# Will this change to a Trainium2 kernel pass its check?

The kernel runs 3 model parts in a row (dcn, ernie, nllbd) on the 8 cores of one Trainium2 chip. It is written with Tile and Bass and kept as a source tree under src/, which a build step joins into one file. The check builds it, runs it in the instruction-level simulator with the race detector on, and compares the outputs with a reference. The source before the change passes.

## The change

~~~diff
--- a/src/common/exchange.py
+++ b/src/common/exchange.py
@@ -31,6 +31,11 @@
         each = ENGINES // len(pairs)
         plan = lambda rank: [(rank ^ 1, dst, src, each) for dst, src in pairs]
         self._full(plan, [d for d, _ in pairs], late)
+    def die(self, landing, source, late=3000):
+        slot = self.free.pop(0)
+        plan = lambda rank: [(rank ^ q, landing[:, q - 1], source(q), 5) for q in (1, 2, 3)]
+        self._send(slot, plan)
+        self.c.wait_inc(slot, 15, acquire=[landing], expected_ns=late)
     def gather_half(self, dst, src, late=3000):
         plan = lambda rank: [(2 * p + rank % 2, dst(rank // 2), src, 4) for p in range(4)]
         self._full(plan, [dst(p) for p in range(4)], late)
--- a/src/common/norms.py
+++ b/src/common/norms.py
@@ -3,6 +3,7 @@
 ACT = mybir.ActivationFunctionType
 TABLES = "natural_log_exp_and_others"
 def rstd(k, out, var, eps, scale=1.0):
+    k.nc.scalar.preload_act_table_set(TABLES)
     k.nc.scalar.activation(out, var, ACT.Ln, bias=k.eps[eps][: out.shape[0], :], scale=scale)
     k.nc.scalar.activation(out, out, ACT.Exp, scale=-0.5)
 def column_sums(k, bank, parts, width):
--- a/src/common/softmax.py
+++ b/src/common/softmax.py
@@ -2,7 +2,7 @@
 ALU = mybir.AluOpType
 ACT = mybir.ActivationFunctionType
 AX = mybir.AxisListType
-def rows(k, scores, out, cols, parts, scale, scaler=None):
+def rows(k, scores, out, cols, parts, scale):
     nc, n = k.nc, len(scores)
     top, total, inv = (cols[:, i : i + 1] for i in range(3))
     for i, s in enumerate(scores):
@@ -16,5 +16,5 @@
         nc.vector.tensor_tensor(total, parts[:, 1, 0:1], parts[:, 1, 1:2], op=ALU.add)
     nc.vector.reciprocal(inv, total if n > 1 else parts[:, 1, 0:1])
     for o in out:
-        (scaler or nc.vector).tensor_scalar(o, o, inv, None, op0=ALU.mult)
+        nc.vector.tensor_scalar(o, o, inv, None, op0=ALU.mult)
 
--- a/src/common/stream.py
+++ b/src/common/stream.py
@@ -1,13 +1,15 @@
+import math
 from concourse import mybir
 from src.common.spmd import span
-SLOT = 8 * 1024
+SLOT = 4 * 1024
 def fetch(tc, engine, sem, moves, tiles):
     with tc.tile_critical(done={(sem, 16 * len(moves)): tiles}):
         for dst, src in moves:
             engine.dma_start(out=dst, in_=src).then_inc(sem, 16)
 class Load:
-    def __init__(self, name, shape, parts, slots=1):
-        self.name, self.shape, self.parts, self.slots = name, shape, parts, slots
+    def __init__(self, name, shape, parts):
+        self.name, self.shape, self.parts = name, shape, parts
+        self.slots = -(-2 * math.prod(shape) // SLOT)
 class Stream:
     def __init__(self, tc, pool, base, slots, engine):
         self.tc, self.pool, self.base, self.n, self.engine = tc, pool, base, slots, engine
--- a/src/dcn/out.py
+++ b/src/dcn/out.py
@@ -10,10 +10,11 @@
         t = k.new(f"dcn.out{i}")
         k.nc.scalar.copy(t[:], pt[:n].rearrange("p m f -> p (m f)"))
         tiles.append(t)
+        yield 0.8
     def pieces(rank):
         cols = slice(rank % 2 * c.HALF, (rank % 2 + 1) * c.HALF)
         return [
             (c.rows_of(k.y0, tile, cols), t[:], share) for t, tile, share in zip(tiles, c.row_tiles(rank // 2), (4, 6, 6))
         ]
-    return k.exchange.to_rank0(pieces)
+    k.done0 = k.exchange.to_rank0(pieces)
 
--- a/src/dcn/plan.py
+++ b/src/dcn/plan.py
@@ -43,6 +43,6 @@
         return Load("dcn." + n, shape, rows_own_first(core, w[n], c.HALF, full))
     def d1(i):
         return Load(f"dcn.d1.{i}", shape, rows_own_first(core, w["d1"], c.HALF, slice(i * c.HALF, (i + 1) * c.HALF)))
-    d2 = Load("dcn.d2", (4 * c.KT, c.HALF), rows_own_first(core, w["d2"], 2 * c.HALF, full), slots=2)
+    d2 = Load("dcn.d2", (4 * c.KT, c.HALF), rows_own_first(core, w["d2"], 2 * c.HALF, full))
     return [square("c0"), d1(0), square("c1"), d1(1), square("c2"), d2, square("d3")]
 
--- a/src/ernie/attention.py
+++ b/src/ernie/attention.py
@@ -44,7 +44,7 @@
     def weights(self, s, turn, ps):
         p = self.p[:, turn % 3]
         out = [p[:, 4 * i : 4 * i + x.shape[1] // 128].rearrange("p t n -> p (t n)") for i, x in enumerate(ps)]
-        softmax.rows(self.k, ps, out, self.k["ernie.st"][:, s], self.k["ernie.tops"][:, s], c.SCALE, self.k.nc.gpsimd)
+        softmax.rows(self.k, ps, out, self.k["ernie.st"][:, s], self.k["ernie.tops"][:, s], c.SCALE)
         return p
     def mix(self, s, turn, p):
         k, nc, tiles = self.k, self.k.nc, s // 2 + 1
@@ -53,11 +53,11 @@
         for t in range(tiles):
             nc.tensor.transpose(pt[:, t, :], p[:, t, :], k.ident[:])
         flipped = self.pt[:, turn % 2, :tiles]
-        (nc.scalar.copy if turn % 2 else nc.vector.tensor_copy)(flipped, pt[:, :tiles])
+        nc.scalar.copy(flipped, pt[:, :tiles])
         out = k.arena.bank(mixed[turn % len(mixed)], (128, 128), F32, name="mix")
         for t in range(tiles):
             nc.tensor.matmul(out[:], lhsT=k["ernie.v"][:, t, :], rhs=flipped[:, t, :], start=t == 0, stop=t == tiles - 1)
         at = s * c.ROWS - self.part.first
         mo = self.mo[:, :, at : at + c.ROWS]
-        (nc.vector.tensor_copy if turn % 2 else nc.scalar.copy)(mo, out[:].rearrange("p (h n) -> p h n", n=c.ROWS))
+        nc.vector.tensor_copy(mo, out[:].rearrange("p (h n) -> p h n", n=c.ROWS))
 
--- a/src/ernie/config.py
+++ b/src/ernie/config.py
@@ -10,7 +10,7 @@
 UNITS = TOK // ROWS
 KEYS = 32
 KEY_TILES = TOK // KEYS
-HIDDEN = 1536
+HIDDEN = 768
 MT = HIDDEN // 128
 SCALE = 0.088388348
 EPS = 1e-6
@@ -26,15 +26,18 @@
     def span(self):
         return slice(self.first, self.first + self.n)
     @property
+    def matmul(self):
+        return self.n / 1900 + 0.002
+    @property
     def units(self):
         return list(reversed(range(self.first // ROWS, (self.first + self.n) // ROWS)))
-EARLY = Part("early", 0, 48, 6, (48,))
-LATE = Part("late", 48, 144, 3, (72, 72))
+EARLY = Part("early", 0, 48, 3, (48,))
+LATE = Part("late", 48, 144, 1, (72, 72))
 def shards():
-    cols = (None, "hbm")
-    out = {f"ernie_w_{n}": cols for n in ("q", "k", "v", "o", "gate", "up")}
-    out["ernie_w_down"] = ("hbm", None)
-    return out
+    die = ("core_b", "hbm")
+    out = {f"ernie_w_{n}": (None, "hbm") for n in ("q", "k", "v", "o")}
+    out |= {f"ernie_w_{n}": (None, die) for n in ("gate", "up")}
+    return out | {"ernie_w_down": (die, None)}
 def rows_of(view, first, n, at):
     return view.rearrange("(n s) f -> n s f", s=STRIDE)[first : first + n, at, :].rearrange("n o f -> n (o f)")
 
--- a/src/ernie/mlp.py
+++ b/src/ernie/mlp.py
@@ -4,66 +4,44 @@
 from src.ernie import config as c
 ALU = mybir.AluOpType
 ACT = mybir.ActivationFunctionType
-class Group:
-    def __init__(self, k, part, first, banks):
-        self.k, self.part, self.first, self.banks = k, part, first, banks
-    def open(self):
-        n = self.part.group
-        self.acc = [Accumulators(self.k, [b], 512 // n, n, used=self.part.n) for b in self.banks]
-    def project(self, half):
-        k = self.k
-        gx = k[self.part.name + ".gx"][:, half * c.KT : (half + 1) * c.KT]
-        for name, acc in zip(("gate", "up"), self.acc):
-            for m in range(self.part.group):
-                chunk, column = divmod(self.first + m, 4)
-                w = k.stream.get(f"ernie.{name}.{chunk}")
-                how = dict(column=column - m, first=half == 0, last=half == 1)
-                project(k, acc, [m], [(w, half * c.KT, gx, c.KT)], **how)
-    def finish(self):
-        k, nc, part = self.k, self.k.nc, self.part
-        n, act = part.group, k[part.name + ".act"]
-        gate, value = (a.tiles[0][:, :, : part.n] for a in self.acc)
-        r = norms.over(k[part.name + ".r"][:], n)
-        g, s, u = (act[:, i] for i in range(3))
-        nc.vector.tensor_tensor(g, gate, r, op=ALU.mult)
-        nc.scalar.activation(s, g, ACT.Silu)
-        nc.vector.tensor_tensor(u, value, r, op=ALU.mult)
-        nc.vector.tensor_tensor(k[part.name + ".hid"][:, self.first : self.first + n, :], s, u, op=ALU.mult)
-def up(k, part, pairs, heads, ready):
-    for n in ("act", "hid"):
-        k.new(f"{part.name}.{n}")
-    groups = [Group(k, part, s, pairs[i % len(pairs)]) for i, s in enumerate(range(0, c.MT, part.group))]
-    cost = part.group * c.KT * 2 * (part.n / 1900 + 0.002)
-    for g in groups[:heads]:
-        g.open()
-        g.project(0)
-        yield cost
-    ready()
-    yield 0.5
-    for i, g in enumerate(groups):
-        if i >= heads:
-            g.open()
-            g.project(0)
-            yield cost
-        g.project(1)
-        g.finish()
-        yield cost
+def up(k, part, pairs):
+    name, n, width = part.name, part.group, 2 * part.n
+    hid, act, gx = k.new(name + ".hid"), k.new(name + ".act"), k[name + ".gx"][:].rearrange("p b a n -> p b (a n)")
+    weights = [k.stream.get("ernie." + w) for w in ("gate", "up")]
+    for turn, first in enumerate(range(0, c.MT, n)):
+        accs = [Accumulators(k, [b], 512 // n, n, used=width) for b in pairs[turn % len(pairs)]]
+        for acc, w in zip(accs, weights):
+            project(k, acc, range(n), [(w, 0, gx, 2 * c.KT)], column=first)
+            yield n * 2 * c.KT * 2 * part.matmul
+        gate, value = (a.tiles[0][:, :, :width] for a in accs)
+        _join(k, gate, value, norms.over(k[name + ".r"][:], n), act[:, turn % 2], hid[:, first : first + n, :])
+        yield 0.3
+def _join(k, gate, value, r, work, out):
+    g, s, u = (work[:, i] for i in range(3))
+    k.nc.vector.tensor_tensor(g, gate, r, op=ALU.mult)
+    k.nc.scalar.activation(s, g, ACT.Silu)
+    k.nc.vector.tensor_tensor(u, value, r, op=ALU.mult)
+    k.nc.vector.tensor_tensor(out, s, u, op=ALU.mult)
 def down(k, part, banks):
-    nc, name = k.nc, part.name
-    w, hid = [k.stream.get(f"ernie.down.{i}") for i in range(3)], k[name + ".hid"]
-    send, out, x = k.new(name + ".part"), k.new(name + ".yo"), k[name + ".x1"]
-    for own in (0, 1):
-        acc = Accumulators(k, banks[own], 512 // (c.KT // len(banks[own])), c.KT, used=part.n)
-        parts = [(w[i], 0, hid[:, 4 * i : 4 * i + 4, :], 4) for i in range(3)]
+    nc, name, n = k.nc, part.name, part.n
+    w, hid = k.stream.get("ernie.down"), k[name + ".hid"]
+    send, out, x, pp = k.new(name + ".part"), k.new(name + ".yo"), k[name + ".x1"], k[name + ".pp"]
+    for half in (1, 0):
+        use = banks[1 - half]
+        acc = Accumulators(k, use, 512 // (c.KT // len(use)), c.KT, used=2 * n)
         for m in range(c.KT):
-            project(k, acc, [m], parts, column=0 if own else c.KT)
-            yield c.MT * (part.n / 1900 + 0.002)
+            project(k, acc, [m], [(w, 0, hid, c.MT)], column=half * c.KT)
+            yield c.MT * 2 * part.matmul
         for m in range(c.KT):
-            if own:
-                nc.vector.tensor_tensor(x[:, m, :], acc(m), x[:, m, :], op=ALU.add)
+            both = acc(m).rearrange("p (a n) -> p a n", a=2)
+            if half:
+                nc.scalar.copy(send[:, 0:3:2, m, :], both)
             else:
-                nc.scalar.copy(send[:, m, :], acc(m))
-        if not own:
-            k.exchange.swap([(k[name + ".pp"][:], send[:])])
-    nc.vector.tensor_tensor(out[:], x[:], k[name + ".pp"][:], op=ALU.add)
+                nc.scalar.copy(send[:, 1, m, :], both[:, 1])
+                nc.vector.tensor_tensor(x[:, m, :], both[:, 0], x[:, m, :], op=ALU.add)
+    k.exchange.die(pp[:], lambda q: send[:, q - 1])
+    yield 1.0
+    nc.vector.tensor_tensor(pp[:, 0], pp[:, 0], pp[:, 1], op=ALU.add)
+    nc.vector.tensor_tensor(x[:], x[:], pp[:, 2], op=ALU.add)
+    nc.vector.tensor_tensor(out[:], x[:], pp[:, 0], op=ALU.add)
 
--- a/src/ernie/oproj.py
+++ b/src/ernie/oproj.py
@@ -7,28 +7,28 @@
     nc, name = k.nc, part.name
     w = k.stream.get("ernie.o")
     acc = Accumulators(k, banks, 512 // (c.KT // len(banks)), c.KT, used=part.n)
-    mo, mp = k[name + ".mo"], k[name + ".mp"]
-    for m in range(c.KT):
-        project(k, acc, [m], [(w, 0, mo, c.HEADS)], last=False)
-    yield c.KT * c.HEADS * (part.n / 1900 + 0.002)
-    for m in range(c.KT):
-        project(k, acc, [m], [(w, c.HEADS, mp, c.HEADS)], first=False)
-    yield c.KT * c.HEADS * (part.n / 1900 + 0.002)
+    for half, mixed in enumerate((k[name + ".mo"], k[name + ".mp"])):
+        for m in range(c.KT):
+            project(k, acc, [m], [(w, half * c.HEADS, mixed, c.HEADS)], first=half == 0, last=half == 1)
+        yield c.KT * c.HEADS * part.matmul
     x, xo = k.new(name + ".x1"), k.new(name + ".x1o")
     for m in range(c.KT):
         at = slice(64 + part.first, 64 + part.first + part.n)
         nc.vector.tensor_tensor(x[:, m, :], acc(m), k["dcn.yo"][:, m, at], op=ALU.add)
     nc.vector.tensor_copy(xo[:], x[:])
-    k.exchange.swap([(k[name + ".x1p"][:], xo[:])])
+    k.exchange.die(k[name + ".x1p"][:], lambda q: xo[:])
     k.new(name + ".gx"), k.new(name + ".sq")
     _scaled(k, part, 0, xo[:])
-def _scaled(k, part, half, x):
-    gx, sq = (k[f"{part.name}.{n}"][:, half * c.KT : (half + 1) * c.KT, :] for n in ("gx", "sq"))
+    yield 1.5
+def _scaled(k, part, q, x):
+    half, pair = q % 2, q // 2
+    gx, sq = (k[f"{part.name}.{n}"][:, half * c.KT : (half + 1) * c.KT, pair, :] for n in ("gx", "sq"))
     norms.gain_and_square(k, x, gx, sq, lambda i: k.ernie_vec.col("g_m", half * c.KT + i))
 def peer(k, part, bank):
     name = part.name
-    _scaled(k, part, 1, k[name + ".x1p"][:])
-    r = k.new(name + ".r")
-    ps = norms.column_sums(k, bank, [k[name + ".sq"][:]], part.n)
+    for q in (1, 2, 3):
+        _scaled(k, part, q, k[name + ".x1p"][:, q - 1])
+    r, sq = k.new(name + ".r"), k[name + ".sq"][:].rearrange("p b a n -> p b (a n)")
+    ps = norms.column_sums(k, bank, [sq], 2 * part.n)
     norms.rstd(k, r[:], ps[:], c.EPS, scale=1.0 / (2 * c.HALF))
 
--- a/src/ernie/plan.py
+++ b/src/ernie/plan.py
@@ -32,7 +32,7 @@
 SHARED = ["ernie.kvall"]
 def part_buffers(part):
     n, tiles, name = part.n, part.units[0] // 2 + 1, part.name
-    block, both = (128, c.KT, n), (128, 2 * c.KT, n)
+    block = (128, c.KT, n)
     attn, rest = name + ".attn", name + ".mlp"
     own = [
         ("p", (128, 3, tiles, 128), BF16, attn, attn),
@@ -40,16 +40,17 @@
         ("mo", (128, c.HEADS, n), BF16, attn, rest),
         ("x1", block, F32, rest, rest),
         ("x1o", block, BF16, rest, rest),
-        ("gx", both, BF16, rest, rest),
-        ("sq", both, BF16, rest, rest),
-        ("r", (128, n), F32, rest, rest),
-        ("act", (128, 3, part.group, n), BF16, rest, rest),
-        ("hid", (128, c.MT, n), BF16, rest, rest),
-        ("part", block, BF16, rest, rest),
+        ("gx", (128, 2 * c.KT, 2, n), BF16, rest, rest),
+        ("sq", (128, 2 * c.KT, 2, n), BF16, rest, rest),
+        ("r", (128, 2 * n), F32, rest, rest),
+        ("act", (128, 2, 3, part.group, 2 * n), BF16, rest, rest),
+        ("hid", (128, c.MT, 2 * n), BF16, rest, rest),
+        ("part", (128, 3, c.KT, n), BF16, rest, rest),
         ("yo", block, BF16, rest, rest),
         *((f"out{i}", (rows, c.HALF), BF16, rest, rest) for i, rows in enumerate(part.tiles)),
     ]
-    landing = [("mp", (128, c.HEADS, n), BF16), ("x1p", block, BF16), ("pp", block, BF16)]
+    three = (128, 3, c.KT, n)
+    landing = [("mp", (128, c.HEADS, n), BF16), ("x1p", three, BF16), ("pp", three, BF16)]
     own += [(s, shape, d, "dcn.load", rest) for s, shape, d in landing]
     return [(f"{name}.{s}", *spec) for s, *spec in own]
 BUFFERS += part_buffers(c.EARLY) + part_buffers(c.LATE)
@@ -66,16 +67,11 @@
     ]
     out = [Load("ernie.kv", (8, 2 * c.DIM), both)]
     out += [Load(f"ernie.q.{i}", (8, cut), cols("q", i)) for i in range(2)]
-    out += [Load("ernie.o", (16, cut), rows_own_first(core, w["o"], 1024, slice(0, cut)), slots=2)]
-    for i in range(c.HIDDEN // cut):
-        out += [Load(f"ernie.{n}.{i}", (8, cut), cols(n, i)) for n in ("gate", "up")]
-    own, other = core.halves(c.HALF)
-    for i in range(3):
-        rows = w["down"][i * 512 : (i + 1) * 512, :]
-        parts = [
-            (lambda t, h=h: t[:, :, h * cut : (h + 1) * cut], rows[:, span(at, cut)].rearrange("(k p) n -> p k n", p=128))
-            for h, at in enumerate((own, other))
-        ]
-        out.append(Load(f"ernie.down.{i}", (4, 2 * cut), parts))
-    return out
+    out += [Load("ernie.o", (16, cut), rows_own_first(core, w["o"], 1024, slice(0, cut)))]
+    out += [Load(f"ernie.{n}", (8, c.HIDDEN), cols(n, 0, c.HIDDEN)) for n in ("gate", "up")]
+    parts = [
+        (lambda t, h=h: t[:, :, h * cut : (h + 1) * cut], w["down"][:, span(at, cut)].rearrange("(k p) n -> p k n", p=128))
+        for h, at in enumerate(core.halves(c.HALF))
+    ]
+    return out + [Load("ernie.down", (c.MT, 2 * cut), parts)]
 
--- a/src/nllbd/layer.py
+++ b/src/nllbd/layer.py
@@ -4,6 +4,7 @@
 def run(k, banks, fill):
     attention.buffers(k)
     x0, x1, x2, out = k["nllbd.take"], k.new("nllbd.x1"), k.new("nllbd.x2"), k.new("nllbd.out")
+    fill(EXCHANGE)
     inputs.norm(k, x0, "a", banks[2:4], fill)
     attention.own(k, banks, fill)
     fill(EXCHANGE)
--- a/src/nllbd/memory.py
+++ b/src/nllbd/memory.py
@@ -14,6 +14,9 @@
         for j in range(c.MEM_TILES):
             nc.tensor.transpose(pt[:, j, :], n[:, j, i * 128 : (i + 1) * 128], k.ident[:])
         (nc.scalar.copy if i % 2 else nc.vector.tensor_copy)(t[:, i, :], pt[:].rearrange("p t n -> p (t n)"))
+        yield 0.4
     proj.heads(k, proj.small(k, "ck"), t, "b_ck", k.new("nllbd.ck")[:], banks[0])
+    yield 1.0
     proj.rows(k, proj.small(k, "cv"), t, c.MEM_TILES, "b_cv", k.new("nllbd.cv")[:], banks[1])
+    yield 1.5
 
--- a/src/nllbd/plan.py
+++ b/src/nllbd/plan.py
@@ -51,5 +51,5 @@
     def whole(name, shape):
         return Load("nllbd." + name, shape, [(lambda t: t[:], w(name))])
     small = [(lambda t, i=i: t[:, i], w(n)) for i, n in enumerate(SMALL)]
-    return [Load("nllbd.small", (8, 8, 128), small, slots=2), whole("up", (8, c.HIDDEN)), whole("down", (32, 128))]
+    return [Load("nllbd.small", (8, 8, 128), small), whole("up", (8, c.HIDDEN)), whole("down", (32, 128))]
 
--- a/src/schedule.py
+++ b/src/schedule.py
@@ -29,7 +29,7 @@
     "late.attn": {"early.attn", "early.mlp", "nllbd.mem", "nllbd.run"},
     "late.mlp": {"early.mlp", "nllbd.mem", "nllbd.run"},
 }
-RING = 15
+RING = 27
 def buffers():
     ring = [("ring", (128, RING * SLOT // 2), BF16, STAGES[0], STAGES[-1])]
     fixed = [(n, s, d, STAGES[0], STAGES[-1]) for n, s, d in consts.BUFFERS]
@@ -51,10 +51,10 @@
             k.new(name)
         shared = [k[n][:] for n in landing] + [k.y0[:, :], k.y1[:, :]]
         me = {e: Core(e) for e in (nc.sync, nc.scalar)}
-        load.fetch(k, load.tiles(k), me)
+        load.vectors(k, nc.scalar)
+        load.fetch(k, load.tiles(k), {nc.sync: me[nc.sync]})
         k.stream = Stream(tc, k.arena.sbuf_pool, k.arena.where["ring"], RING, nc.sync)
         k.stream.follow(loads(ins, me[nc.sync]))
-        load.vectors(k, nc.scalar)
         consts.build(k)
         k.exchange = stack.enter_context(Exchange(tc, sems=48, shared=shared))
         nc.scalar.preload_act_table_set(norms.TABLES)
@@ -68,16 +68,15 @@
         attention.values(k, 0)
         memory.fetch(k, k.nc.sync)
         nllbd_tables.fetch(k, k.nc.sync)
-        front(k, early)
+        rest = other_work(k, late)
+        front(k, early, lambda budget: spend(rest, budget))
         k.nllbd_vec.turn(5)
         nllbd_tables.mask(k)
-        memory.run(k, [6, 7])
-        done0 = dcn_out.send(k, [6, 7])
-        done1 = ernie_out.send(k, early)
-        rest = late_steps(k, late)
+        spend(memory.run(k, [6, 7]), 1e9)
         layer.run(k, [4, 5, 6, 7], lambda budget: spend(rest, budget))
         spend(rest, 1e9)
-        store(k, 0, [(*done0, k.y0[:, :])], k.y0[:, :])
+        done1 = k.done1
+        store(k, 0, [(*k.done0, k.y0[:, :])], k.y0[:, :])
         store(k, 1, [(*done1, k.y1[:, :]), (*k.done2, k.y1[:, :])], k.y1[:, :])
         k.exchange.finish()
 def spend(steps, budget):
@@ -103,23 +102,29 @@
     norm.finish(k)
     last.peer()
     norm.output(k, last.acc)
-def late_steps(k, part):
+def other_work(k, part):
     yield from attention.Attention(k, part, [0, 1], [2], [3]).steps()
+    yield from dcn_out.send(k, [0, 1])
     yield from oproj.run(k, part, [0, 1])
-    yield from mlp.up(k, part, [(2, 3), (0, 1)], 1, lambda: oproj.peer(k, part, 0))
-    yield from mlp.down(k, part, [[0, 1], [2, 3]])
+    oproj.peer(k, part, 2)
+    yield 1.0
+    yield from mlp.up(k, part, [(2, 3), (0, 1)])
+    yield from mlp.down(k, part, [[0, 1, 2, 3]] * 2)
     ernie_out.turn(k, part, [0, 1])
     k.done2 = ernie_out.send(k, part)
-    for name in ("ernie.o", *(f"ernie.{n}.{i}" for n in ("gate", "up", "down") for i in range(3))):
-        k.stream.release(name)
+    k.stream.release(*("ernie." + n for n in ("o", "gate", "up", "down")))
     yield 2.0
 def store(k, i, waits, gathered):
     k.exchange.on_rank0(waits, [ET.SP], lambda: k.nc.sync.dma_start(out=k.outs[i][:, :], in_=gathered))
-def front(k, part):
-    spend(attention.Attention(k, part, [0, 1], [2, 3], [4, 5]).steps(), 1e9)
-    spend(oproj.run(k, part, [6, 7]), 1e9)
-    spend(mlp.up(k, part, [(0, 1), (2, 3)], 2, lambda: oproj.peer(k, part, 4)), 1e9)
-    spend(mlp.down(k, part, [[5], [6]]), 1e9)
-    ernie_out.turn(k, part, [7])
+def front(k, part, fill):
+    spend(attention.Attention(k, part, [4, 5], [6], [7]).steps(), 1e9)
+    fill(5.0)
+    spend(oproj.run(k, part, [4]), 1e9)
+    fill(2.5)
+    oproj.peer(k, part, 5)
+    spend(mlp.up(k, part, [(6, 7), (4, 5)]), 1e9)
+    spend(mlp.down(k, part, [[6], [7]]), 1e9)
+    ernie_out.turn(k, part, [4])
     inputs.hand_over(k, k[part.name + ".out0"])
+    k.done1 = ernie_out.send(k, part)
 
~~~

## Review

The change rewrites the ring slots, the MLP split, the exchange and the interleaving of early and late work. The first question is how STAGES, the lifetimes of buffers and the order of calls are set in src/schedule.py.

~~~text
$ cat -n src/schedule.py | sed -n '1,80p'
1	from contextlib import ExitStack
2	from concourse import mybir
3	from src.common import consts, norms
4	from src.common.arena import Arena
5	from src.common.exchange import Exchange
6	from src.common.kernel import Kernel
7	from src.common.spmd import Core
8	from src.common.stream import SLOT, Stream
9	from src.dcn import config as dcn_config
10	from src.dcn import cross, deep, load, norm
11	from src.dcn import out as dcn_out
12	from src.dcn import plan as dcn_plan
13	from src.ernie import attention, mlp, oproj, qkv
14	from src.ernie import config as ernie_config
15	from src.ernie import out as ernie_out
16	from src.ernie import plan as ernie_plan
17	from src.ernie import tables as ernie_tables
18	from src.nllbd import config as nllbd_config
19	from src.nllbd import inputs, layer, memory
20	from src.nllbd import plan as nllbd_plan
21	from src.nllbd import tables as nllbd_tables
22	BF16 = mybir.dt.bfloat16
23	ET = mybir.EngineType
24	STAGES = [
25	    *("dcn.load", "dcn.c0", "dcn.d1", "dcn.c1", "dcn.d2", "dcn.d3", "ernie.qkv"),
26	    *("early.attn", "early.mlp", "nllbd.mem", "nllbd.run", "late.attn", "late.mlp"),
27	]
28	BESIDE = {
29	    "late.attn": {"early.attn", "early.mlp", "nllbd.mem", "nllbd.run"},
30	    "late.mlp": {"early.mlp", "nllbd.mem", "nllbd.run"},
31	}
32	RING = 15
33	def buffers():
34	    ring = [("ring", (128, RING * SLOT // 2), BF16, STAGES[0], STAGES[-1])]
35	    fixed = [(n, s, d, STAGES[0], STAGES[-1]) for n, s, d in consts.BUFFERS]
36	    return ring + fixed + dcn_plan.BUFFERS + ernie_plan.BUFFERS + nllbd_plan.BUFFERS
37	def shards():
38	    return dcn_config.shards() | ernie_config.shards() | nllbd_config.shards()
39	def loads(ins, core):
40	    return dcn_plan.loads(ins, core) + ernie_plan.loads(ins, core) + nllbd_plan.loads(ins, core)
41	def run(tc, ins, outs):
42	    nc = tc.nc
43	    k = Kernel(tc, ins, outs)
44	    with ExitStack() as stack:
45	        k.arena = Arena(tc, STAGES, buffers(), BESIDE)
46	        k.arena.open(stack)
47	        k.y0 = nc.dram_tensor("y0_rank0", [1024, 1024], BF16)
48	        k.y1 = nc.dram_tensor("y1_rank0", [768, 1024], BF16)
49	        landing = dcn_plan.SHARED + ernie_plan.SHARED + nllbd_plan.SHARED
50	        for name in landing:
51	            k.new(name)
52	        shared = [k[n][:] for n in landing] + [k.y0[:, :], k.y1[:, :]]
53	        me = {e: Core(e) for e in (nc.sync, nc.scalar)}
54	        load.fetch(k, load.tiles(k), me)
55	        k.stream = Stream(tc, k.arena.sbuf_pool, k.arena.where["ring"], RING, nc.sync)
56	        k.stream.follow(loads(ins, me[nc.sync]))
57	        load.vectors(k, nc.scalar)
58	        consts.build(k)
59	        k.exchange = stack.enter_context(Exchange(tc, sems=48, shared=shared))
60	        nc.scalar.preload_act_table_set(norms.TABLES)
61	        stages(k, me)
62	def stages(k, me):
63	    with k.tc.manual_schedule(engines={ET.PE, ET.Activation, ET.DVE, ET.Pool}):
64	        first_layer(k, me)
65	        early, late = ernie_config.EARLY, ernie_config.LATE
66	        qkv.own(k)
67	        qkv.peer(k)
68	        attention.values(k, 0)
69	        memory.fetch(k, k.nc.sync)
70	        nllbd_tables.fetch(k, k.nc.sync)
71	        front(k, early)
72	        k.nllbd_vec.turn(5)
73	        nllbd_tables.mask(k)
74	        memory.run(k, [6, 7])
75	        done0 = dcn_out.send(k, [6, 7])
76	        done1 = ernie_out.send(k, early)
77	        rest = late_steps(k, late)
78	        layer.run(k, [4, 5, 6, 7], lambda budget: spend(rest, budget))
79	        spend(rest, 1e9)
80	        store(k, 0, [(*done0, k.y0[:, :])], k.y0[:, :])
~~~

src/schedule.py builds the allocator from STAGES, the buffers and BESIDE. The question is how offsets in SBUF and banks in PSUM are assigned in src/common/arena.py and what decides that two buffers may share bytes.

~~~text
$ cat -n src/common/arena.py | sed -n '1,42p'
1	from concourse import bass, mybir
2	LIMIT = 207 * 1024
3	BANKS = 8
4	BANK_BYTES = 2048
5	def _size(shape, dtype):
6	    n = mybir.dt.size(dtype)
7	    for d in shape[1:]:
8	        n *= d
9	    return -(-n // 64) * 64
10	class Arena:
11	    def __init__(self, tc, stages, buffers, beside):
12	        self.tc, self.where, self.specs, self.when = tc, {}, {}, {}
13	        place = {name: i for i, name in enumerate(stages)}
14	        for name, shape, dtype, first, last in buffers:
15	            assert name not in self.specs, name
16	            self.specs[name] = (shape, dtype)
17	            used = set(stages[place[first] : place[last] + 1])
18	            self.when[name] = used, used.union(*(beside.get(s, ()) for s in used))
19	        self._place()
20	    def _meet(self, a, b):
21	        (a, near_a), (b, near_b) = self.when[a], self.when[b]
22	        return bool(a & near_b or b & near_a)
23	    def _place(self):
24	        size = {n: _size(*spec) for n, spec in self.specs.items()}
25	        for name in sorted(size, key=lambda n: (-size[n], n)):
26	            at = 0
27	            for lo, hi in sorted((self.where[o], self.where[o] + size[o]) for o in self.where if self._meet(o, name)):
28	                if at + size[name] <= lo:
29	                    break
30	                at = max(at, hi)
31	            self.where[name] = at
32	        self.top = max(self.where[n] + size[n] for n in size)
33	        assert self.top <= LIMIT, f"SBUF plan needs {self.top} bytes per partition: {sorted((-s, n) for n, s in size.items())[:50]}"
34	    def open(self, stack):
35	        self.sbuf_pool = stack.enter_context(self.tc.tile_pool(name="arena", bufs=1))
36	        self.psum_pool = stack.enter_context(self.tc.tile_pool(name="banks", bufs=1, space=bass.MemoryType.PSUM))
37	    def sb(self, name):
38	        shape, dtype = self.specs[name]
39	        return self.sbuf_pool.tile(list(shape), dtype, name=name.replace(".", "_"), offset=self.where[name])
40	    def bank(self, index, shape, dtype=mybir.dt.float32, name="acc"):
41	        assert _size(shape, dtype) <= BANK_BYTES and index < BANKS, (index, shape)
42	        return self.psum_pool.tile(list(shape), dtype, name=name, offset=index * BANK_BYTES)
~~~

The lines show that _place lets two buffers share bytes only where _meet is false. The send of the dcn output moves into the filler that runs inside the early stage. The question is which stages the dcn buffers, with dcn.out and dcn.yo, are alive in.

~~~text
$ cat -n src/dcn/plan.py | sed -n '1,47p'
1	from concourse import mybir
2	from src.common.stream import Load, rows_own_first
3	from src.dcn import config as c
4	F32, BF16 = mybir.dt.float32, mybir.dt.bfloat16
5	BLOCK = (128, c.KT, c.ROWS)
6	BUFFERS = [
7	    ("dcn.n0", (c.LEAD, 2, c.HALF), BF16, "dcn.load", "dcn.load"),
8	    ("dcn.n1", (c.NEXT, 2, c.HALF), BF16, "dcn.load", "dcn.load"),
9	    ("dcn.n2", (c.NEXT, 2, c.HALF), BF16, "dcn.load", "dcn.load"),
10	    ("dcn.vec.rows", (36, 128), BF16, "dcn.load", "dcn.load"),
11	    ("dcn.vec.cols", (128, 36), F32, "dcn.load", "dcn.d3"),
12	    ("dcn.x0o", BLOCK, BF16, "dcn.load", "dcn.d2"),
13	    ("dcn.x0p", BLOCK, BF16, "dcn.load", "dcn.d2"),
14	    ("dcn.x1o", BLOCK, BF16, "dcn.c0", "dcn.d2"),
15	    ("dcn.x1p", BLOCK, BF16, "dcn.load", "dcn.c1"),
16	    ("dcn.x2o", BLOCK, BF16, "dcn.c1", "dcn.d2"),
17	    ("dcn.x2p", BLOCK, BF16, "dcn.load", "dcn.d2"),
18	    ("dcn.x3o", BLOCK, BF16, "dcn.d2", "dcn.d2"),
19	    ("dcn.h1o", (128, 2 * c.KT, c.ROWS), BF16, "dcn.d1", "dcn.d3"),
20	    ("dcn.h1p", (128, 2 * c.KT, c.ROWS), BF16, "dcn.load", "dcn.d2"),
21	    ("dcn.h2o", BLOCK, BF16, "dcn.d2", "ernie.qkv"),
22	    ("dcn.h2p", BLOCK, BF16, "dcn.load", "dcn.d3"),
23	    ("dcn.tmp", (128, 2, c.ROWS), BF16, "dcn.load", "dcn.d2"),
24	    ("dcn.cen", BLOCK, BF16, "dcn.d2", "dcn.d3"),
25	    ("dcn.sq", BLOCK, BF16, "dcn.d2", "dcn.d2"),
26	    ("dcn.stat.o", (128, 2, c.ROWS), F32, "dcn.d2", "ernie.qkv"),
27	    ("dcn.stat.p", (128, 2, c.ROWS), F32, "dcn.load", "dcn.d3"),
28	    ("dcn.work", BLOCK, F32, "dcn.d3", "dcn.d3"),
29	    ("dcn.t", BLOCK, BF16, "dcn.d3", "dcn.d3"),
30	    ("dcn.ab", (128, 2, c.ROWS), BF16, "dcn.d3", "dcn.d3"),
31	    ("dcn.small", (128, 3, c.ROWS), F32, "dcn.d3", "dcn.d3"),
32	    ("dcn.yo", BLOCK, BF16, "dcn.d3", "late.mlp"),
33	    ("dcn.yp", (128, c.KT, 2 * c.NEXT), BF16, "dcn.load", "ernie.qkv"),
34	    ("dcn.out0", (c.LEAD, c.HALF), BF16, "early.mlp", "early.mlp"),
35	    ("dcn.out1", (c.NEXT, c.HALF), BF16, "early.mlp", "early.mlp"),
36	    ("dcn.out2", (c.NEXT, c.HALF), BF16, "early.mlp", "early.mlp"),
37	]
38	SHARED = ["dcn.x1p", "dcn.x2p", "dcn.h1p", "dcn.h2p", "dcn.stat.p", "dcn.yp"]
39	def loads(ins, core):
40	    w = {n: ins[f"dcn_w_{n}"] for n in ("c0", "c1", "c2", "d1", "d2", "d3")}
41	    full, shape = slice(0, c.HALF), (2 * c.KT, c.HALF)
42	    def square(n):
43	        return Load("dcn." + n, shape, rows_own_first(core, w[n], c.HALF, full))
44	    def d1(i):
45	        return Load(f"dcn.d1.{i}", shape, rows_own_first(core, w["d1"], c.HALF, slice(i * c.HALF, (i + 1) * c.HALF)))
46	    d2 = Load("dcn.d2", (4 * c.KT, c.HALF), rows_own_first(core, w["d2"], 2 * c.HALF, full), slots=2)
47	    return [square("c0"), d1(0), square("c1"), d1(1), square("c2"), d2, square("d3")]
~~~

Whether the nllbd buffers may share bytes with early and late ones depends on their stages. The question is which lifetimes src/nllbd/plan.py gives.

~~~text
$ cat -n src/nllbd/plan.py | sed -n '1,54p'
1	from concourse import mybir
2	from src.common.stream import Load
3	from src.nllbd import config as c
4	F32, BF16 = mybir.dt.float32, mybir.dt.bfloat16
5	ALL = (128, c.KT, c.POS)
6	WIDE = (c.POS, 1024)
7	NORMS = ("g_a", "b_a", "g_c", "b_c", "g_m", "b_m")
8	OWN = ("b_q", "b_k", "b_cq", "b_ck", "b_up")
9	BIAS_ROWS = ("b_v", "b_cv", "b_o", "b_co", "b_down")
10	ROWS = 8 * len(NORMS) + 4 + 4
11	SMALL = ("ck", "cv", "q", "k", "v", "o", "cq", "co")
12	MEM, RUN = "nllbd.mem", "nllbd.run"
13	BUFFERS = [
14	    ("nllbd.vec.rows", (ROWS, 128), BF16, "dcn.load", MEM),
15	    ("nllbd.vec.cols", (128, ROWS), F32, "dcn.load", RUN),
16	    ("nllbd.rows", (1, len(BIAS_ROWS), 128), BF16, "dcn.load", RUN),
17	    ("nllbd.tq", (c.POS, 1), F32, "dcn.load", MEM),
18	    ("nllbd.tk", (c.POS, c.POS), F32, "dcn.load", MEM),
19	    ("nllbd.mask", (c.POS, c.POS), BF16, "dcn.load", RUN),
20	    ("nllbd.mem.n", (128, c.MEM_TILES, 1024), BF16, "early.attn", MEM),
21	    ("nllbd.mem.t", (128, c.KT, c.MEM), BF16, MEM, MEM),
22	    ("nllbd.ck", (128, c.MEM), BF16, MEM, RUN),
23	    ("nllbd.cv", (128, c.MEM_TILES, c.OWN), BF16, MEM, RUN),
24	    ("nllbd.take", WIDE, BF16, "dcn.load", RUN),
25	    ("nllbd.x1", WIDE, F32, RUN, RUN),
26	    ("nllbd.x2", WIDE, F32, RUN, RUN),
27	    ("nllbd.xn", WIDE, BF16, RUN, RUN),
28	    ("nllbd.bn", (c.POS, 2, 6), F32, RUN, RUN),
29	    ("nllbd.mv", (c.POS, 4), F32, RUN, RUN),
30	    ("nllbd.h", ALL, BF16, RUN, RUN),
31	    ("nllbd.qk", (128, 2, c.POS), BF16, RUN, RUN),
32	    ("nllbd.v", (c.POS, 1, c.OWN), BF16, RUN, RUN),
33	    ("nllbd.p", (c.POS, 2, c.MEM), BF16, RUN, RUN),
34	    ("nllbd.pt", (128, 2, c.MEM_TILES, c.POS), BF16, RUN, RUN),
35	    ("nllbd.st", (c.POS, 4, 3), F32, RUN, RUN),
36	    ("nllbd.tops", (c.POS, 4, 2, 2), F32, RUN, RUN),
37	    ("nllbd.mix", (128, 2, c.POS), BF16, RUN, RUN),
38	    ("nllbd.y", (c.POS, 3, c.OWN), BF16, RUN, RUN),
39	    ("nllbd.hid", (128, 4 * c.POS), BF16, RUN, RUN),
40	    ("nllbd.out", WIDE, BF16, RUN, RUN),
41	]
42	LANDING = [
43	    *((f"nllbd.m{i}", ALL, BF16, "dcn.load", RUN) for i in range(2)),
44	    *((f"nllbd.y{i}", (c.POS, 8, c.OWN), BF16, "dcn.load", RUN) for i in range(3)),
45	    ("nllbd.hall", (128, 8, 4 * c.POS), BF16, "dcn.load", RUN),
46	]
47	BUFFERS += LANDING
48	SHARED = ["nllbd.take", *(name for name, *_ in LANDING)]
49	def loads(ins, core):
50	    w = lambda n: ins["nllbd_w_" + n].rearrange("(k p) n -> p k n", p=128)
51	    def whole(name, shape):
52	        return Load("nllbd." + name, shape, [(lambda t: t[:], w(name))])
53	    small = [(lambda t, i=i: t[:, i], w(n)) for i, n in enumerate(SMALL)]
54	    return [Load("nllbd.small", (8, 8, 128), small, slots=2), whole("up", (8, c.HIDDEN)), whole("down", (32, 128))]
~~~

The filler starts with the late attention. The question is which buffers Attention makes new, what it sends, and what its steps cost.

~~~text
$ cat -n src/ernie/attention.py | sed -n '1,62p'
1	from concourse import mybir
2	from src.common import softmax
3	from src.ernie import config as c
4	F32, BF16 = mybir.dt.float32, mybir.dt.bfloat16
5	def values(k, bank):
6	    pt = k.arena.bank(bank, (128, c.KEY_TILES, c.DIM), BF16, name="turn")
7	    vt = k.new("ernie.vt")
8	    k.nc.scalar.copy(vt[:], k["ernie.kvall"][:, :, 1, :].rearrange("p j (t n) -> p t j n", n=c.KEYS))
9	    for t in range(c.KEY_TILES):
10	        k.nc.tensor.transpose(pt[:, t, :], vt[:, t].rearrange("p j n -> p (j n)"), k.ident[:])
11	    k.nc.vector.tensor_copy(k.new("ernie.v")[:], pt[:])
12	    k.new("ernie.st"), k.new("ernie.tops")
13	class Attention:
14	    def __init__(self, k, part, scores, turned, mixed):
15	        self.k, self.part = k, part
16	        self.banks = scores, turned, mixed
17	        self.p, self.pt, self.mo = (k.new(f"{part.name}.{n}") for n in ("p", "pt", "mo"))
18	    def steps(self):
19	        pending = None
20	        for turn, s in enumerate(self.part.units):
21	            now = (s, turn, self.weights(s, turn, self.scores(s, turn)))
22	            if pending:
23	                self.mix(*pending)
24	            pending = now
25	            yield 0.6 + 0.25 * (s // 2 + 1)
26	        self.mix(*pending)
27	        self.k.exchange.swap([(self.k[f"{self.part.name}.mp"][:], self.mo[:])])
28	        yield 1.0
29	    def scores(self, s, turn):
30	        k, nc, tiles = self.k, self.k.nc, s // 2 + 1
31	        keys = k["ernie.kvall"][:, :, 0, :].rearrange("p j (t n) -> p t j n", n=c.KEYS)
32	        rows = k["ernie.q"][:, s].rearrange("p h n -> p (h n)")
33	        banks, out = self.banks[0], []
34	        for first in range(0, tiles, 4):
35	            n = min(4, tiles - first)
36	            at = banks[(first // 4 if tiles > 4 else turn) % len(banks)]
37	            ps = k.arena.bank(at, (128, 4, 4, c.KEYS), F32, name="score")
38	            last = first + n == tiles
39	            nc.tensor.matmul(ps[:, :n], lhsT=rows, rhs=keys[:, first : first + n], start=True, stop=not last)
40	            if last:
41	                nc.tensor.matmul(ps[:, n - 1], lhsT=k.ident[:], rhs=k["ernie.mask"][:, s % 2], start=False, stop=True)
42	            out.append(ps[:, :n].rearrange("p t j n -> p (t j n)"))
43	        return out
44	    def weights(self, s, turn, ps):
45	        p = self.p[:, turn % 3]
46	        out = [p[:, 4 * i : 4 * i + x.shape[1] // 128].rearrange("p t n -> p (t n)") for i, x in enumerate(ps)]
47	        softmax.rows(self.k, ps, out, self.k["ernie.st"][:, s], self.k["ernie.tops"][:, s], c.SCALE, self.k.nc.gpsimd)
48	        return p
49	    def mix(self, s, turn, p):
50	        k, nc, tiles = self.k, self.k.nc, s // 2 + 1
51	        _, turned, mixed = self.banks
52	        pt = k.arena.bank(turned[turn % len(turned)], (128, c.KEY_TILES, 128), BF16, name="turn")
53	        for t in range(tiles):
54	            nc.tensor.transpose(pt[:, t, :], p[:, t, :], k.ident[:])
55	        flipped = self.pt[:, turn % 2, :tiles]
56	        (nc.scalar.copy if turn % 2 else nc.vector.tensor_copy)(flipped, pt[:, :tiles])
57	        out = k.arena.bank(mixed[turn % len(mixed)], (128, 128), F32, name="mix")
58	        for t in range(tiles):
59	            nc.tensor.matmul(out[:], lhsT=k["ernie.v"][:, t, :], rhs=flipped[:, t, :], start=t == 0, stop=t == tiles - 1)
60	        at = s * c.ROWS - self.part.first
61	        mo = self.mo[:, :, at : at + c.ROWS]
62	        (nc.vector.tensor_copy if turn % 2 else nc.scalar.copy)(mo, out[:].rearrange("p (h n) -> p h n", n=c.ROWS))
~~~

The second part of src/schedule.py holds the old filler and front. The question is how spend consumes a generator.

~~~text
$ cat -n src/schedule.py | sed -n '80,124p'
80	        store(k, 0, [(*done0, k.y0[:, :])], k.y0[:, :])
81	        store(k, 1, [(*done1, k.y1[:, :]), (*k.done2, k.y1[:, :])], k.y1[:, :])
82	        k.exchange.finish()
83	def spend(steps, budget):
84	    while budget > 0 and (t := next(steps, None)) is not None:
85	        budget -= t
86	def first_layer(k, me):
87	    nc = k.nc
88	    load.turn(k)
89	    ernie_tables.fetch(k, me[nc.scalar], nc.scalar)
90	    k.dcn_vec.turn(6)
91	    k.dcn_vec.add("d3", "n", dcn_config.KT)
92	    k.tmp = k.new("dcn.tmp")
93	    cross.layer(k, 0, [0, 1])
94	    deep.first(k, 0, [2, 3])
95	    cross.layer(k, 1, [0, 1])
96	    deep.first(k, 1, [4, 5])
97	    cross.layer(k, 2, [0, 1])
98	    deep.second(k, 0, 2, lambda: norm.center(k, 6))
99	    deep.second(k, 1, 3, lambda: norm.variance(k, 7))
100	    ernie_tables.build(k, 6)
101	    last = deep.Third(k, [0, 1, 4, 5])
102	    last.own()
103	    norm.finish(k)
104	    last.peer()
105	    norm.output(k, last.acc)
106	def late_steps(k, part):
107	    yield from attention.Attention(k, part, [0, 1], [2], [3]).steps()
108	    yield from oproj.run(k, part, [0, 1])
109	    yield from mlp.up(k, part, [(2, 3), (0, 1)], 1, lambda: oproj.peer(k, part, 0))
110	    yield from mlp.down(k, part, [[0, 1], [2, 3]])
111	    ernie_out.turn(k, part, [0, 1])
112	    k.done2 = ernie_out.send(k, part)
113	    for name in ("ernie.o", *(f"ernie.{n}.{i}" for n in ("gate", "up", "down") for i in range(3))):
114	        k.stream.release(name)
115	    yield 2.0
116	def store(k, i, waits, gathered):
117	    k.exchange.on_rank0(waits, [ET.SP], lambda: k.nc.sync.dma_start(out=k.outs[i][:, :], in_=gathered))
118	def front(k, part):
119	    spend(attention.Attention(k, part, [0, 1], [2, 3], [4, 5]).steps(), 1e9)
120	    spend(oproj.run(k, part, [6, 7]), 1e9)
121	    spend(mlp.up(k, part, [(0, 1), (2, 3)], 2, lambda: oproj.peer(k, part, 4)), 1e9)
122	    spend(mlp.down(k, part, [[5], [6]]), 1e9)
123	    ernie_out.turn(k, part, [7])
124	    inputs.hand_over(k, k[part.name + ".out0"])
~~~

Late attention costs 14.9 plus 1.0 and front gives only 5.0 and 2.5, so dcn_out.send falls into layer.run while lines 34 to 36 of src/dcn/plan.py keep dcn.out0 to dcn.out2 in early.mlp. That is the first hazard, bytes shared with nllbd.run. Others are banks and semaphore counts. Whether two tiles may overlap in bytes depends on how Tile treats a tile with an explicit offset. The docs may state the rule in words. The question is which pages speak of tiles that share bytes through offset and of their release.

~~~text
$ grep -rnE 'offset=|overlap|releas' docs
(library or docs, not printed)
~~~

The order inside the layer decides when the filler reaches dcn_out.send. The question is which nllbd tiles are made before that point and read after it.

~~~text
$ cat -n src/nllbd/layer.py | sed -n '1,23p'
1	from src.nllbd import attention, inputs, mlp, proj
2	from src.nllbd import config as c
3	EXCHANGE = 3.0
4	def run(k, banks, fill):
5	    attention.buffers(k)
6	    x0, x1, x2, out = k["nllbd.take"], k.new("nllbd.x1"), k.new("nllbd.x2"), k.new("nllbd.out")
7	    inputs.norm(k, x0, "a", banks[2:4], fill)
8	    attention.own(k, banks, fill)
9	    fill(EXCHANGE)
10	    proj.output(k, 0, proj.small(k, "o"), k["nllbd.m0"], "b_o", x0, x1, banks[0], fill)
11	    inputs.norm(k, x1, "c", banks[2:4], fill)
12	    attention.cross(k, banks, fill)
13	    fill(EXCHANGE)
14	    proj.output(k, 1, proj.small(k, "co"), k["nllbd.m1"], "b_co", x1, x2, banks[0], fill)
15	    k.stream.release("nllbd.small")
16	    inputs.norm(k, x2, "m", banks[2:4], fill)
17	    hidden = mlp.up(k, banks[0])
18	    fill(EXCHANGE)
19	    proj.output(k, 2, k.stream.get("nllbd.down"), hidden, "b_down", x2, out, banks[1], fill)
20	    k.stream.release("nllbd.down")
21	    rows = k.outs[2].rearrange("(i j) f -> j i f", j=2)
22	    for j in range(2):
23	        k.nc.sync.dma_start(out=rows[j], in_=out[j * c.PART : (j + 1) * c.PART, :])
~~~

The layer hands the filler to inputs.norm. The question is where the norm calls it and which tiles stand around that point.

~~~text
$ cat -n src/nllbd/inputs.py | sed -n '1,39p'
1	from concourse import mybir
2	from src.common import norms
3	from src.nllbd import config as c
4	ALU = mybir.AluOpType
5	ACT = mybir.ActivationFunctionType
6	HALVES = (slice(0, 512), slice(512, 1024))
7	def hand_over(k, source):
8	    take = k["nllbd.take"]
9	    def plan(rank):
10	        pair, half = divmod(rank, 2)
11	        if pair % 2 == 0:
12	            return []
13	        rows = slice(pair // 2 * c.PART, (pair // 2 + 1) * c.PART)
14	        return [(to, take[rows, HALVES[half]], source[:], 2) for to in range(8)]
15	    k.exchange.scatter(plan, 8, [take[:]])
16	def norm(k, x, which, banks, fill):
17	    nc, v = k.nc, k.nllbd_vec
18	    bn, mv, xn, h = (k.new("nllbd." + n) for n in ("bn", "mv", "xn", "h"))
19	    for i, cols in enumerate(HALVES):
20	        nc.vector.bn_stats(bn[:, i, :], x[:, cols])
21	    nc.vector.bn_aggr(mv[:, 0:2], bn[:])
22	    mean, r, shift = mv[:, 0:1], mv[:, 2:3], mv[:, 3:4]
23	    norms.rstd(k, r, mv[:, 1:2], c.EPS)
24	    nc.vector.tensor_scalar(shift, mean, r, -1.0, op0=ALU.mult, op1=ALU.mult)
25	    nc.vector.tensor_scalar(xn[:, HALVES[0]], x[:, HALVES[0]], mean, r, op0=ALU.subtract, op1=ALU.mult)
26	    nc.scalar.activation(xn[:, HALVES[1]], x[:, HALVES[1]], ACT.Identity, scale=r, bias=shift)
27	    fill(1.5)
28	    for half, bank in enumerate(banks):
29	        pt = k.arena.bank(bank, (128, 4, c.POS), mybir.dt.bfloat16, name="turn")
30	        for i in range(4):
31	            at = (4 * half + i) * 128
32	            nc.tensor.transpose(pt[:, i, :], xn[:, at : at + 128], k.ident[: c.POS, : c.POS])
33	        for i in range(4):
34	            b = 4 * half + i
35	            gain, bias = v.col("g_" + which, b), v.col("b_" + which, b)
36	            if i % 2:
37	                nc.scalar.activation(h[:, b, :], pt[:, i, :], ACT.Identity, scale=gain, bias=bias)
38	            else:
39	                nc.vector.tensor_scalar(h[:, b, :], pt[:, i, :], gain, bias, op0=ALU.mult, op1=ALU.add)
~~~

The norm calls the filler at line 27 of src/nllbd/inputs.py, and the layer hands it to the attention of nllbd next. The question is which buffers the attention makes new and in what order relative to the filler.

~~~text
$ cat -n src/nllbd/attention.py | sed -n '1,48p'
1	from concourse import mybir
2	from src.common import softmax
3	from src.nllbd import config as c
4	from src.nllbd import proj
5	F32, BF16 = mybir.dt.float32, mybir.dt.bfloat16
6	def attend(k, q, keys, v, mask, step, banks, fill):
7	    nc = k.nc
8	    n = keys.shape[1]
9	    tiles = -(-n // 128)
10	    rows = n // tiles
11	    p, pt = k["nllbd.p"], k["nllbd.pt"]
12	    for h in range(c.HEADS):
13	        at = slice(h * c.DIM, (h + 1) * c.DIM)
14	        s = k.arena.bank(banks[h], (c.POS, n), F32, name="score")
15	        nc.tensor.matmul(s[:], lhsT=q[at, :], rhs=keys[at, :], start=True, stop=mask is None)
16	        if mask is not None:
17	            nc.tensor.matmul(s[:], lhsT=k.ident[: c.POS, : c.POS], rhs=mask, start=False, stop=True)
18	        unit = 2 * step + h
19	        softmax.rows(k, [s[:]], [p[:, h, :n]], k["nllbd.st"][:, unit], k["nllbd.tops"][:, unit], c.SCALE)
20	    fill(1.0)
21	    mixed = k.arena.bank(banks[0], (128, c.POS), F32, name="mix")
22	    for h in range(c.HEADS):
23	        turned = k.arena.bank(banks[2 + h], (rows, tiles, c.POS), BF16, name="turn")
24	        for t in range(tiles):
25	            nc.tensor.transpose(turned[:, t, :], p[:, h, t * rows : (t + 1) * rows], k.ident[: c.POS, : c.POS])
26	        (nc.scalar.copy if h else nc.vector.tensor_copy)(pt[:rows, h, :tiles], turned[:])
27	        for t in range(tiles):
28	            nc.tensor.matmul(
29	                mixed[h * c.DIM : (h + 1) * c.DIM, :], lhsT=v(h, t), rhs=pt[:rows, h, t, :], start=t == 0, stop=t == tiles - 1
30	            )
31	    out = k["nllbd.mix"][:, step, :]
32	    nc.vector.tensor_copy(out, mixed[:])
33	    k.exchange.gather_all(k[f"nllbd.m{step}"][:], out)
34	def buffers(k):
35	    for n in ("p", "pt", "st", "tops", "mix", "qk", "y"):
36	        k.new("nllbd." + n)
37	def own(k, banks, fill):
38	    h, qk, v = k["nllbd.h"], k["nllbd.qk"], k.new("nllbd.v")
39	    proj.heads(k, proj.small(k, "q"), h, "b_q", qk[:, 0, :], banks[0])
40	    proj.heads(k, proj.small(k, "k"), h, "b_k", qk[:, 1, :], banks[1])
41	    proj.rows(k, proj.small(k, "v"), h, 1, "b_v", v[:], banks[2])
42	    part = lambda h, t: v[:, t, h * c.DIM : (h + 1) * c.DIM]
43	    attend(k, qk[:, 0, :], qk[:, 1, :], part, k["nllbd.mask"][:], 0, banks, fill)
44	def cross(k, banks, fill):
45	    qk, cv = k["nllbd.qk"], k["nllbd.cv"]
46	    proj.heads(k, proj.small(k, "cq"), k["nllbd.h"], "b_cq", qk[:, 0, :], banks[2])
47	    part = lambda h, t: cv[:, t, h * c.DIM : (h + 1) * c.DIM]
48	    attend(k, qk[:, 0, :], k["nllbd.ck"][:], part, None, 1, banks, fill)
~~~

The docs grep pointed to 02-tile.md lines 48 to 61 on tiles with an offset. By _place, nllbd.cv and dcn.out0 both get 193536 (ring 110592 plus 82944). The question is what Tile does when an older tile on overwritten bytes is read again.

~~~text
$ cat -n docs/trainium-docs/programming-models/02-tile.md | sed -n '44,75p'
(library or docs, not printed)
~~~

By line 48 of 02-tile.md, a tile placed by offset gets its first write only after the last use of any tile that was written before it on the same bytes. The engines and order of the instructions behind the filler decide whether the wait closes a cycle. The question is which engines rows in src/common/softmax.py uses to make the probabilities that meet nllbd.cv.

~~~text
$ cat -n src/common/softmax.py | sed -n '1,19p'
1	from concourse import mybir
2	ALU = mybir.AluOpType
3	ACT = mybir.ActivationFunctionType
4	AX = mybir.AxisListType
5	def rows(k, scores, out, cols, parts, scale, scaler=None):
6	    nc, n = k.nc, len(scores)
7	    top, total, inv = (cols[:, i : i + 1] for i in range(3))
8	    for i, s in enumerate(scores):
9	        nc.vector.tensor_reduce(parts[:, 0, i : i + 1], s, axis=AX.XY if len(s.shape) > 2 else AX.X, op=ALU.max)
10	    if n > 1:
11	        nc.vector.tensor_tensor(parts[:, 0, 0:1], parts[:, 0, 0:1], parts[:, 0, 1:2], op=ALU.max)
12	    nc.vector.tensor_scalar(top, parts[:, 0, 0:1], -scale, None, op0=ALU.mult)
13	    for i, s in enumerate(scores):
14	        nc.scalar.activation(out[i], s, ACT.Exp, bias=top, scale=scale, accum_out=parts[:, 1, i : i + 1])
15	    if n > 1:
16	        nc.vector.tensor_tensor(total, parts[:, 1, 0:1], parts[:, 1, 1:2], op=ALU.add)
17	    nc.vector.reciprocal(inv, total if n > 1 else parts[:, 1, 0:1])
18	    for o in out:
19	        (scaler or nc.vector).tensor_scalar(o, o, inv, None, op0=ALU.mult)
~~~

The diff has the scalar engine writing dcn.out0 at line 11 of src/dcn/out.py, and line 14 of src/common/softmax.py showed the scalar engine making the probabilities of attention.cross. With nllbd.cv on the same bytes, both accesses stand in the manual order. The question is whether the check stops on that cycle of waits.

## Verdict

1. The change moves dcn_out.send into other_work, behind late attention, while src/dcn/plan.py lines 34-36 keep dcn.out0-2 in early.mlp. Before, the send stood between memory.run and layer.run.
2. Late attention costs 14.9 + 1.0. Front's fills take five units, layer.run's fill(3.0) three, norm's fill(1.5) the last unit and the swap. attend's fill(1.0) in attention.own then writes dcn.out0 and dcn.out1 in the nllbd.run stage.
3. Arena._meet sees no meeting of early.mlp with nllbd.mem or nllbd.run. By hand, with ring 27 x 4096 = 110592, _place puts dcn.out0 at ring + 82944 (1024 bytes) and nllbd.cv there too (768 bytes).
4. memory.run writes nllbd.cv earlier; attention.cross reads it later. Tile makes a first write wait for the last use of older tiles on its bytes. The scalar copy to dcn.out0 (src/dcn/out.py line 11) waits for cross's matmuls with nllbd.cv. These need the scalar Exp of softmax.rows, which stands behind that copy in the manual scalar order: a cycle.
5. Exchange.die counts 3 x 5 = 15, matching its wait. Banks: late work 0-3, front and layer 4-7 (src/schedule.py line 78).
6. The cycle weighs most: deadlock.

Forecast: deadlock.

## The check

~~~text
tile_stack_dcn_ernie_nllbd.py: 37 modules, 1374 lines
E   concourse.bass_interp.DeadlockException: Deadlock detected!
E   Tile dcn_out0_3524 (needed by I-3525, InstTensorCopy from src/dcn/out.py:11) is waiting for a slot of tag 'offset=193536 bytes=1024 bufs=1 align_bytes=32' of pool 'arena' (bufs=1); live tiles on the bytes of that tag's free slots: nllbd_cv_3186.
E   If tiles on the same bytes must be live at the same time, give one of them other bytes, for example with offset= or a larger ring window.
Core 0 deadlocked waiting for tile slot dcn_out0_3524 (space=SB, bytes=131072, tag=Some("offset=193536 bytes=1024 bufs=1 align_bytes=32_arena_95")) in I-3525
(cores stuck: [0]; every core's waits and its program are in check.log)
1 failed
~~~

## Finding the cause

The check stopped on tile dcn_out0 waiting for the bytes of nllbd_cv at offset 193536, as forecast. The change also hands load.fetch one engine in place of two. The question is whether src/dcn/load.py accepts that.

~~~text
$ cat -n src/dcn/load.py | sed -n '1,28p'
1	from concourse import mybir
2	from src.common.spmd import span
3	from src.common.vectors import Vectors
4	from src.dcn import config as c
5	BF16 = mybir.dt.bfloat16
6	def tiles(k):
7	    return [k.new(f"dcn.n{i}") for i in range(3)]
8	def fetch(k, tiles, cores):
9	    turns = list(cores.items())
10	    for h in range(2):
11	        for i, t in enumerate(tiles):
12	            engine, core = turns[(3 * h + i) % len(turns)]
13	            tile = list(c.row_tiles(core.pair))[i]
14	            engine.dma_start(out=t[:, h, :], in_=c.rows_of(k.ins["dcn_x"], tile, span(core.halves(c.HALF)[h], c.HALF)))
15	def vectors(k, engine):
16	    v = {n: k.ins[f"dcn_b_{n}"] for n in ("c0", "c1", "c2", "d1", "d2", "d3", "n")} | {"g": k.ins["dcn_g_n"]}
17	    k.dcn_vec = Vectors(k, "dcn.vec", [(n, [a]) for n, a in v.items()], engine)
18	def turn(k):
19	    tiles = [k[f"dcn.n{i}"] for i in range(3)]
20	    for h, name in enumerate(("dcn.x0o", "dcn.x0p")):
21	        out = k.new(name)
22	        pt = k.arena.bank(4 + h, (128, c.KT, c.ROWS), BF16, name="turn")
23	        for kt in range(c.KT):
24	            for t, (n, at, *_) in zip(tiles, c.row_tiles(0)):
25	                k.nc.tensor.transpose(pt[:, kt, at : at + n], t[:, h, kt * 128 : (kt + 1) * 128], k.ident[:n, :n])
26	        half = c.KT // 2
27	        k.nc.scalar.copy(out[:, :half], pt[:, :half])
28	        k.nc.vector.tensor_copy(out[:, half:], pt[:, half:])
~~~

The tiles dcn.out0 to dcn.out2 are sources of remote transfers. The question is what lib/concourse/tile.py says about local_sem and the reuse of source bytes.

~~~text
$ grep -rnE local_sem lib/concourse/tile.py
(library or docs, not printed)
~~~

A longer lifetime for the dcn.out tiles depends on where the send can run. The question is which order the changed src/schedule.py now has for the filler, the front and the layer.

~~~text
$ grep -rnE 'fill|rest|spend|yield|send\(' src/schedule.py
71:        rest = other_work(k, late)
72:        front(k, early, lambda budget: spend(rest, budget))
75:        spend(memory.run(k, [6, 7]), 1e9)
76:        layer.run(k, [4, 5, 6, 7], lambda budget: spend(rest, budget))
77:        spend(rest, 1e9)
82:def spend(steps, budget):
106:    yield from attention.Attention(k, part, [0, 1], [2], [3]).steps()
107:    yield from dcn_out.send(k, [0, 1])
108:    yield from oproj.run(k, part, [0, 1])
110:    yield 1.0
111:    yield from mlp.up(k, part, [(2, 3), (0, 1)])
112:    yield from mlp.down(k, part, [[0, 1, 2, 3]] * 2)
114:    k.done2 = ernie_out.send(k, part)
116:    yield 2.0
119:def front(k, part, fill):
120:    spend(attention.Attention(k, part, [4, 5], [6], [7]).steps(), 1e9)
121:    fill(5.0)
122:    spend(oproj.run(k, part, [4]), 1e9)
123:    fill(2.5)
125:    spend(mlp.up(k, part, [(6, 7), (4, 5)]), 1e9)
126:    spend(mlp.down(k, part, [[6], [7]]), 1e9)
129:    k.done1 = ernie_out.send(k, part)
~~~

Lines 9 to 14 of src/dcn/load.py accept one engine, the grep of tile.py only pointed to local_sem lines and left the source rule unread, and src/schedule.py puts the send at line 107, behind late attention. The question is whether longer lifetimes for dcn.out0 to dcn.out2 cure the stop.

The message names dcn_out0, written by the scalar copy at src/dcn/out.py line 11, waiting for bytes of the live tile nllbd_cv at offset 193536. src/dcn/plan.py lines 34 to 36 declare dcn.out0 to dcn.out2 for early.mlp alone, so Arena._meet lets them share bytes with nllbd.mem and nllbd.run buffers. The change put `yield from dcn_out.send(k, [0, 1])` (src/schedule.py line 107) behind late attention in the filler. The fills of front and layer.run reach it at fill(1.0) of attend in attention.own, after memory.run wrote nllbd.cv and before attention.cross reads it. The copy waits for that read, and that read needs scalar instructions that stand behind the copy in the manual order.

~~~diff
--- a/src/dcn/plan.py
+++ b/src/dcn/plan.py
@@ -31,9 +31,9 @@
     ("dcn.small", (128, 3, c.ROWS), F32, "dcn.d3", "dcn.d3"),
     ("dcn.yo", BLOCK, BF16, "dcn.d3", "late.mlp"),
     ("dcn.yp", (128, c.KT, 2 * c.NEXT), BF16, "dcn.load", "ernie.qkv"),
-    ("dcn.out0", (c.LEAD, c.HALF), BF16, "early.mlp", "early.mlp"),
-    ("dcn.out1", (c.NEXT, c.HALF), BF16, "early.mlp", "early.mlp"),
-    ("dcn.out2", (c.NEXT, c.HALF), BF16, "early.mlp", "early.mlp"),
+    ("dcn.out0", (c.LEAD, c.HALF), BF16, "early.mlp", "nllbd.run"),
+    ("dcn.out1", (c.NEXT, c.HALF), BF16, "early.mlp", "nllbd.run"),
+    ("dcn.out2", (c.NEXT, c.HALF), BF16, "early.mlp", "nllbd.run"),
 ]
 SHARED = ["dcn.x1p", "dcn.x2p", "dcn.h1p", "dcn.h2p", "dcn.stat.p", "dcn.yp"]
 def loads(ins, core):
~~~

The three tiles likely get bytes that no buffer of early.mlp, nllbd.mem, nllbd.run, late.attn or late.mlp shares, the plan likely stays under the limit of 211968 bytes, the scheduler finds an order, and the check passes on 8 cores.

~~~text
tile_stack_dcn_ernie_nllbd.py: 37 modules, 1374 lines
Relative error of output 0 in the simulator: 4.282e-03
Relative error of output 1 in the simulator: 5.258e-03
Relative error of output 2 in the simulator: 6.212e-03
1 passed
~~~

## Why

src/dcn/plan.py declared dcn.out0 to dcn.out2 for early.mlp alone, so the placement could put them on bytes of nllbd.cv. The build stopped there: dcn_out0, written by the scalar copy at src/dcn/out.py line 11, waited for nllbd_cv. attention.cross reads that tile later, in matmuls that need a scalar Exp standing behind the copy in the manual order. Declaring the three tiles through nllbd.run, with nothing else edited, made the check pass. The old send already stood between memory.run and layer.run, so its move alone does not explain the stop; the new buffer sizes also enter the placement, and the runs do not isolate them.

To carry away: lifetimes ending at early.mlp passed in the old source and failed in the changed one with dcn.out0 on bytes of the live nllbd.cv, while lifetimes through nllbd.run held there.

Read before the verdict: src/schedule.py:1-80, src/common/arena.py:1-42, src/dcn/plan.py:1-47, src/nllbd/plan.py:1-54, src/ernie/attention.py:1-62, src/schedule.py:80-124, src/nllbd/layer.py:1-23, src/nllbd/inputs.py:1-39, src/nllbd/attention.py:1-48, docs/trainium-docs/programming-models/02-tile.md:44-75, src/common/softmax.py:1-19.
